# Will this change to a Trainium2 kernel pass its check?

The kernel runs 3 model parts in a row (sana, mpt1b, qwenmoe) on the 8 cores of one Trainium2 chip. It is written with Tile and Bass and kept as a source tree under src/, which a build step joins into one file. The check builds it, runs it in the instruction-level simulator with the race detector on, and compares the outputs with a reference. The source before the change passes.

## The change

~~~diff
--- a/src/common/section.py
+++ b/src/common/section.py
@@ -6,14 +6,12 @@
             self.used = (*self.used, name)
         return super().__getitem__(name)
 @contextmanager
-def section(k, name, apart=()):
+def section(k, name):
     end = k.sem("done." + name)
     k.buf.used = ()
     done = {(end, 1): []}
     with k.tc.tile_critical(name=name, done=done):
         yield
         k.nc.gpsimd.nop().then_inc(end, 1)
-        done[(end, 1)] += [k.buf[n][:] for n in k.buf.used if n not in apart]
-        for n in apart:
-            done[(k.sem("done." + n), 1)] = [k.buf[n][:]]
+        done[(end, 1)] += [k.buf[n][:] for n in k.buf.used]
 
--- a/src/mpt1b/attend.py
+++ b/src/mpt1b/attend.py
@@ -12,25 +12,27 @@
         nc.tensor.wait_ge(k.free[n % 4], n // 4)
         q, keys = b["m.qkT"][:, h, P * i : P * (i + 1)], b["m.qkT"][:, 2 + h, 0:width]
         nc.tensor.matmul(k.bank[n % 4][:, 0:width], q, keys, start=True, stop=True).then_inc(k.full[n % 4], 1)
+    if i == 0:
+        nc.vector.wait_ge(k.sem("alibi"), 3)
     for h in range(2):
         n, j = SCORE[i] + h, 2 * i + h
-        s, p = b["m.s"][:, h, 0:width], b["m.p"][:, h, 0:width]
-        top, total, inv = (b[x][:, j : j + 1] for x in ("m.max", "m.sum", "m.inv"))
-        if j == 0:
-            nc.vector.wait_ge(k.sem("alibi"), 3)
+        s, p, bias = b["m.s"][:, h, 0:width], b["m.p"][:, h, 0:width], b["m.alibi"][:, h, 384 - width : 384]
+        top, total = b["m.max"][:, j : j + 1], b["m.sum"][:, j : j + 1]
         nc.vector.wait_ge(k.full[n % 4], n // 4 + 1)
-        bias = b["m.alibi"][:, h, 384 - width : 384]
         nc.vector.scalar_tensor_tensor(s, k.bank[n % 4][:, 0:width], SCALE, bias, ALU.mult, ALU.add).then_inc(k.free[n % 4], 1)
         nc.vector.wait_ge(k.free[n % 4], n // 4 + 1)
         nc.vector.tensor_reduce(top, s, AX.X, ALU.max, negate=True).then_inc(v, 1)
-        nc.scalar.wait_ge(v, 3 * j + 1)
+        nc.scalar.wait_ge(v, 6 * i + h + 1)
         if i:
             m = PROBS + j - 2
             nc.scalar.wait_ge(k.full[4 + m % 3], m // 3 + 1)
         nc.scalar.activation(p, s, ACT.Exp, bias=top, accum_out=total).then_inc(a, 1)
+    for h in range(2):
+        j = 2 * i + h
+        p, inv = b["m.p"][:, h, 0:width], b["m.inv"][:, j : j + 1]
         nc.vector.wait_ge(a, j + 1)
-        nc.vector.reciprocal(inv, total).then_inc(v, 1)
-        nc.vector.wait_ge(v, 3 * j + 2)
+        nc.vector.reciprocal(inv, b["m.sum"][:, j : j + 1]).then_inc(v, 1)
+        nc.vector.wait_ge(v, 6 * i + 2 * h + 3)
         nc.vector.tensor_scalar(p, p, inv, None, ALU.mult).then_inc(v, 1)
 def mix(k, i):
     nc, b = k.nc, k.buf
@@ -39,7 +41,7 @@
         j = 2 * i + h
         m, n = PROBS + j, ATTEND[i] + h
         bank = k.bank[4 + m % 3][:].bitcast(BF)
-        nc.tensor.wait_ge(k.sem("soft_v"), 3 * j + 3)
+        nc.tensor.wait_ge(k.sem("soft_v"), 6 * i + 2 * h + 4)
         nc.tensor.wait_ge(k.free[4 + m % 3], m // 3)
         flip(nc, bank, [b["m.p"][:, h, P * r : P * (r + 1)] for r in range(i + 1)], b["ident"]).then_inc(k.full[4 + m % 3], 1)
         nc.scalar.wait_ge(k.full[4 + m % 3], m // 3 + 1)
--- a/src/mpt1b/config.py
+++ b/src/mpt1b/config.py
@@ -5,10 +5,10 @@
 HEAD = 128
 SCALE = 0.088388348
 MID = 1024
-QK, V, SCORE, ATTEND, OUT = (28, 30, 36), (29, 33, 39), (31, 37, 43), (34, 40, 45), (42, 47, 48)
-UP = ((49, 50), (55, 62), (68, 71))
-DOWN = ((51, 52, 53, 54), (63, 66, 67, 70), (72, 73, 75, 76))
-LN_IN, PROBS, F_MID, F_UP = 36, 45, (51, 52, 53), ((54, 55), (56, 59), (62, 63))
+QK, V, SCORE, ATTEND, OUT = (28, 30, 36), (29, 33, 39), (31, 37, 42), (34, 40, 45), (44, 47, 48)
+UP = ((49, 50), (55, 56), (69, 71))
+DOWN = ((51, 52, 53, 54), (61, 64, 65, 68), (72, 74, 75, 76))
+LN_IN, PROBS, F_MID, F_UP = 36, 45, (51, 52, 53), ((54, 55), (56, 58), (62, 63))
 TURN, REDUCE, SIDE_END = 2, 5, 8
 G_A, G_M = 42, 58
 
--- a/src/mpt1b/ln_in.py
+++ b/src/mpt1b/ln_in.py
@@ -9,6 +9,7 @@
     return k.buf[f"y0_{i + 1}"][:].rearrange("p r c -> p (r c)")[:, 0:DIM]
 def keep_residual(k, i):
     rows = k.buf[f"y0_{i + 1}"][:].rearrange("p r c -> p (r c)")
+    k.nc.sync.wait_ge(arrival(k, "y0", i + 1), 16)
     k.nc.sync.dma_start(out=k.buf["m.res"][:, i, :], in_=rows[:, bass.ds(k.core * COLS, COLS)]).then_inc(k.sem(f"m.res{i}"), 16)
 def measure(k, i):
     k.nc.vector.wait_ge(arrival(k, "y0", i + 1), 16)
@@ -20,8 +21,4 @@
     ln_rows.normalize(k, NORM, i, _rows(k, i), k.buf["m.z"][:, i % 2, :])
 def turn(k, i):
     ln_rows.turn(k, NORM, i, k.buf["m.z"][:, i % 2, :], k.buf["m.h"][:, i])
-def wait_read(k, engine):
-    engine.wait_ge(k.sem("mln_z"), 3)
-    for i in range(3):
-        engine.wait_ge(k.sem(f"m.res{i}"), 16)
 
--- a/src/mpt1b/plan.py
+++ b/src/mpt1b/plan.py
@@ -54,7 +54,7 @@
     return lambda slot: [(slot[:, :, :], source.rearrange("(c p) n -> p c n", p=P))]
 def loads(k):
     i, square, w = k.ins, (CHUNKS, COLS), k.ins["mpt1b_w_up"]
-    places = {"v": (10, None), "o": (11, None), "q": (0, sana.KV + 6), "k": (1, sana.KV + 7)}
+    places = {"v": (10, None), "q": (0, sana.KV + 6), "k": (1, sana.KV + 7), "o": (11, None)}
     first = [(f"m.w{n}", narrow(j), square, _chunks(i[f"mpt1b_w_{n}"][:, :]), after) for n, (j, after) in places.items()]
     free = (sana.QUERY + 3, sana.OUT + 3, sana.OUT + 3, sana.UP + 3)
     up = [(f"m.up{j}", narrow(2 + j), (4, MID), _chunks(w[512 * j : 512 * (j + 1), :]), free[j]) for j in range(4)]
--- a/src/qwenmoe/config.py
+++ b/src/qwenmoe/config.py
@@ -6,9 +6,9 @@
 PAST = 256
 SCALE = 0.088388348
 ROWS = 32
-SUM, QK, V, SCORE, MIX, OUT, ACC_END = 56, 60, 61, 64, 69, 74, 77
+SUM, QK, V, SCORE, MIX, OUT, ACC_END = 57, 62, 63, 66, 70, 73, 77
 KEYS = (20, 21, 24, 28, 29, 31, 34, 35)
-RMS, F_QUERY, F_PROBS, F_MIX, FLIP_END = 57, 58, 60, 61, 64
+RMS, F_QUERY, F_PROBS, F_MIX, FLIP_END = 57, 59, 60, 61, 64
 G_A = 60
 BIAS_PARTS, ANGLE_PARTS = 3, 2
 EPS = 1e-6
--- a/src/qwenmoe/plan.py
+++ b/src/qwenmoe/plan.py
@@ -1,7 +1,7 @@
 from src.common.kit import BF, F32, P
 from src.common.stream import TAIL, narrow
 from src.mpt1b import config as mpt
-from src.qwenmoe.config import CHUNKS, COLS, EXTRA, PAST, QK, ROWS, TOKENS, V
+from src.qwenmoe.config import CHUNKS, COLS, EXTRA, PAST, QK, ROWS, TOKENS
 CORE = ("core_a", "core_b", "hbm")
 SHARDS = {
     "qwenmoe_w_q": (None, CORE), "qwenmoe_w_k": (None, CORE), "qwenmoe_w_v": (None, CORE), "qwenmoe_w_o": (None, CORE),
@@ -57,9 +57,9 @@
 def loads(k):
     i, square = k.ins, (CHUNKS, COLS)
     keys = _cache_loads(k, "k", (narrow(8), narrow(9)), (None, None))
-    places = {"q": (("c", 0), None), "k": (("c", 8192), None), "v": (narrow(10), mpt.V[2])}
+    places = {"q": (narrow(10), mpt.V[2]), "k": (narrow(11), mpt.OUT[2]), "v": (("work", 0), mpt.ATTEND[2] + 1)}
     first = [(f"q.w{n}", at, square, _chunks(i[f"qwenmoe_w_{n}"][:, :]), after) for n, (at, after) in places.items()]
-    values = _cache_loads(k, "v", (("c", 0), ("c", 8192)), (QK, QK))
-    last = [("q.wo", narrow(10), square, _chunks(i["qwenmoe_w_o"][:, :]), V)]
+    values = _cache_loads(k, "v", (("c", 0), ("c", 8192)), (None, None))
+    last = [("q.wo", narrow(10), square, _chunks(i["qwenmoe_w_o"][:, :]), QK)]
     return keys, first, values + last
 
--- a/src/sana/down.py
+++ b/src/sana/down.py
@@ -12,8 +12,4 @@
     nc.vector.tensor_tensor(b["ys"][:, t, :], acc, b["x1"][:, t, :], op=ALU.add).then_inc(k.free[n % 4], 1)
     nc.gpsimd.wait_ge(k.free[n % 4], n // 4 + 1)
     gather_rows(k, b[f"y0_{t}"][:], b["ys"][:, t, :], arrival(k, "y0", t))
-def gathered(k):
-    for t in DOWN_ORDER:
-        k.nc.sync.wait_ge(arrival(k, "y0", t), 16)
-        k.nc.sync.nop().then_inc(k.sem(f"done.y0_{t}"), 1)
 
--- a/src/schedule.py
+++ b/src/schedule.py
@@ -18,6 +18,7 @@
 from src.qwenmoe import project as q_project
 from src.qwenmoe import rows as q_rows
 from src.sana import down, ln_in, ln_mid, mix, out, plan, project, state, up
+ROW_SENDS = (1 + 4 * 8) + 3 * 3 + 3
 SENDS = (1 + 4 * 8) + (3 * 5 + 1) + 4
 def store_rows(k, out, t, name):
     k.nc.sync.dma_start(out=k.outs[out][t * P : (t + 1) * P, :], in_=name.rearrange("p r c -> p (r c)"))
@@ -33,29 +34,23 @@
         m_first, m_ups, m_downs = m_plan.loads(k)
         q_keys, q_first, q_last = q_plan.loads(k)
         stream.place_loads(k, [*first, *m_first, *q_keys, *m_ups, *m_downs, *q_first, *q_last])
-        tiles = [f"y0_{t}" for t in range(4)]
-        with section(k, "sana", apart=tiles):
-            sana_loads(k, [*first, *q_keys, *m_first])
+        with section(k, "rows"):
+            sana_loads(k, [*first, *q_keys[0:1], *m_first[0:3]])
             sana_attention(k)
             mix.wait_gathered(k, k.nc.sync)
-            stream.issue(k, m_ups[0:1])
+            stream.issue(k, [*q_keys[1:2], *m_first[3:4]])
             sana_mlp(k)
             up.wait_input(k, k.nc.sync)
-            stream.issue(k, m_ups[1:2])
-            down.gathered(k)
-        for t in (1, 2, 3, 0):
-            store_rows(k, 0, t, k.buf[tiles[t]])
-        with section(k, "mpt"):
+            stream.issue(k, m_ups[0:2])
             for i in range(3):
                 m_ln_in.keep_residual(k, i)
             stream.issue(k, [*m_ups[2:4], *m_downs[0:2]])
-            m_ln_in.wait_read(k, k.nc.sync)
-            stream.issue(k, q_first[0:2])
             mpt_attention(k)
             m_up.wait_input(k, k.nc.sync)
-            stream.issue(k, [*m_downs[2:4], *q_first[2:3]])
-        with section(k, "mlp"):
+            stream.issue(k, [*m_downs[2:4], *q_first])
             mpt_mlp(k)
+        for t in range(4):
+            store_rows(k, 0, t, k.buf[f"y0_{t}"])
         with section(k, "tokens"):
             qwen_scores(k, q_last)
         store_rows(k, 1, 0, k.buf["m.y1_0"])
@@ -131,33 +126,32 @@
     ln_mid.root(k, 0)
     out.step(k, 2)
     ln_mid.normalize(k, 0)
-    pe.warm(k, 10, 2)
+    pe.warm(k, 6, 2)
     ln_mid.turn(k, 0)
     ln_mid.root(k, 1)
+    ln_mid.normalize(k, 1)
     out.step(k, 3)
-    ln_mid.normalize(k, 1)
+    ln_mid.turn(k, 1)
+    keys.turn(k, 2)
+    ln_mid.root(k, 2)
+    ln_mid.normalize(k, 2)
     pe.warm(k, 10, 2)
-    ln_mid.turn(k, 1)
-    ln_mid.root(k, 2)
-    keys.turn(k, 2)
+    ln_mid.turn(k, 2)
     pe.warm(k, 8, 2)
     up.step(k, 0)
-    ln_mid.normalize(k, 2)
-    ln_mid.turn(k, 2)
     ln_mid.root(k, 3)
+    ln_mid.normalize(k, 3)
+    ln_mid.turn(k, 3)
     up.step(k, 1)
     up.turn(k, 0)
-    ln_mid.normalize(k, 3)
-    ln_mid.turn(k, 3)
     keys.turn(k, 3)
-    pe.warm(k, 10, 2)
-    keys.turn(k, 4)
     up.step(k, 2)
     up.turn(k, 1)
-    keys.turn(k, 5)
-    up.step(k, 3)
+    keys.turn(k, 4)
     up.turn(k, 2)
     pe.warm(k, 8, 2)
+    up.step(k, 3)
+    keys.turn(k, 5)
     up.turn(k, 3)
     acts.use(k, acts.LOG_EXP)
     pe.warm(k, 8, 2)
@@ -186,21 +180,23 @@
         qkv.turn(k, i)
         if i:
             attend.mix(k, i - 1)
+    attend.score(k, 2)
     m_out.step(k, 0)
     q_rows.send_residual(k)
-    attend.score(k, 2)
+    attend.mix(k, 2)
     m_ln_mid.root(k, 0)
-    attend.mix(k, 2)
+    m_ln_mid.normalize(k, 0)
     m_out.step(k, 1)
-    m_ln_mid.normalize(k, 0)
     m_ln_mid.turn(k, 0)
     m_ln_mid.root(k, 1)
+    m_ln_mid.normalize(k, 1)
     m_out.step(k, 2)
-    m_ln_mid.normalize(k, 1)
     m_ln_mid.turn(k, 1)
+    pe.warm(k, 12, 5)
     m_ln_mid.root(k, 2)
     m_ln_mid.normalize(k, 2)
     m_ln_mid.turn(k, 2)
+    pe.warm(k, 12, 5)
 def mpt_mlp(k):
     acts.use(k, acts.GELU)
     q_project.load(k)
@@ -213,27 +209,33 @@
     m_down.wait_parts(k, 0)
     q_rows.send_parts(k)
     m_up.step(k, 1, 0)
+    m_up.step(k, 1, 1)
     q_rows.add_up(k)
     q_rows.wait_parts(k)
     m_down.scatter(k, 0)
     q_rows.measure(k)
     m_up.turn(k, 1, 0)
     q_rows.turn(k)
+    m_up.turn(k, 1, 1)
+    m_down.step(k, 1, 0)
     q_project.project(k)
+    for t in range(4):
+        k.nc.gpsimd.wait_ge(exchange.arrival(k, "y0", t), 16)
+    k.nc.gpsimd.wait_ge(k.sem("sent"), 16 * ROW_SENDS)
 def qwen_scores(k, loads):
     stream.issue(k, loads)
-    m_up.step(k, 1, 1)
+    m_down.step(k, 1, 1)
     q_project.rotate(k)
     acts.use(k, acts.LOG_EXP)
     q_attend.turn(k)
-    m_up.turn(k, 1, 1)
-    m_down.step(k, 1, 0)
+    m_down.step(k, 1, 2)
     q_attend.score(k)
-    m_down.step(k, 1, 1)
-    q_attend.top(k)
-    m_down.step(k, 1, 2)
     m_down.reduce(k, 0)
     q_project.keep_residual(k)
+    q_attend.top(k)
+    m_down.step(k, 1, 3)
+    m_down.wait_parts(k, 1)
+    m_down.scatter(k, 1)
     q_attend.soften(k)
     acts.use(k, acts.GELU)
     m_up.step(k, 2, 0)
@@ -241,19 +243,15 @@
     k.nc.gpsimd.wait_ge(exchange.arrival(k, "y1", 0), 16)
 def qwen_mix(k):
     q_attend.mix(k)
-    m_down.step(k, 1, 3)
-    m_down.wait_parts(k, 1)
-    m_down.scatter(k, 1)
+    m_up.step(k, 2, 1)
     q_attend.send(k)
-    m_up.step(k, 2, 1)
     for g in range(2):
         m_up.turn(k, 2, g)
     m_down.step(k, 2, 0)
-    m_down.step(k, 2, 1)
     m_down.reduce(k, 1)
     q_out.step(k)
-    m_down.step(k, 2, 2)
-    m_down.step(k, 2, 3)
+    for c in range(1, 4):
+        m_down.step(k, 2, c)
     m_down.wait_parts(k, 2)
     m_down.scatter(k, 2)
     m_down.reduce(k, 2)
~~~

## Review

The diff merges three critical sections of src/schedule.py into one named rows and moves many steps. In which order do the old phases of src/schedule.py issue the loads and steps, and what waits stand in them?

~~~text
$ cat -n src/schedule.py | sed -n '19,98p'
19	from src.qwenmoe import rows as q_rows
20	from src.sana import down, ln_in, ln_mid, mix, out, plan, project, state, up
21	SENDS = (1 + 4 * 8) + (3 * 5 + 1) + 4
22	def store_rows(k, out, t, name):
23	    k.nc.sync.dma_start(out=k.outs[out][t * P : (t + 1) * P, :], in_=name.rearrange("p r c -> p (r c)"))
24	def run(tc, ins, outs):
25	    with ExitStack() as stack:
26	        k = Kit(tc, ins, outs)
27	        open_arena(stack, k)
28	        consts.tables(k)
29	        alibi.table(k)
30	        for buffers in (consts.BUFFERS, plan.BUFFERS, m_plan.BUFFERS, m_plan.MLP_BUFFERS, q_plan.EARLY_BUFFERS, q_plan.BUFFERS):
31	            place(k, buffers)
32	        first = plan.loads(k)
33	        m_first, m_ups, m_downs = m_plan.loads(k)
34	        q_keys, q_first, q_last = q_plan.loads(k)
35	        stream.place_loads(k, [*first, *m_first, *q_keys, *m_ups, *m_downs, *q_first, *q_last])
36	        tiles = [f"y0_{t}" for t in range(4)]
37	        with section(k, "sana", apart=tiles):
38	            sana_loads(k, [*first, *q_keys, *m_first])
39	            sana_attention(k)
40	            mix.wait_gathered(k, k.nc.sync)
41	            stream.issue(k, m_ups[0:1])
42	            sana_mlp(k)
43	            up.wait_input(k, k.nc.sync)
44	            stream.issue(k, m_ups[1:2])
45	            down.gathered(k)
46	        for t in (1, 2, 3, 0):
47	            store_rows(k, 0, t, k.buf[tiles[t]])
48	        with section(k, "mpt"):
49	            for i in range(3):
50	                m_ln_in.keep_residual(k, i)
51	            stream.issue(k, [*m_ups[2:4], *m_downs[0:2]])
52	            m_ln_in.wait_read(k, k.nc.sync)
53	            stream.issue(k, q_first[0:2])
54	            mpt_attention(k)
55	            m_up.wait_input(k, k.nc.sync)
56	            stream.issue(k, [*m_downs[2:4], *q_first[2:3]])
57	        with section(k, "mlp"):
58	            mpt_mlp(k)
59	        with section(k, "tokens"):
60	            qwen_scores(k, q_last)
61	        store_rows(k, 1, 0, k.buf["m.y1_0"])
62	        with section(k, "decode"):
63	            qwen_mix(k)
64	        for i in (1, 2):
65	            store_rows(k, 1, i, k.buf[f"m.y1_{i}"])
66	        k.nc.sync.dma_start(out=outs[2][:, :], in_=k.buf["q.y2"][:].rearrange("t r c -> t (r c)"))
67	def sana_loads(k, loads):
68	    exchange.open_doors(k)
69	    plan.load_rests(k)
70	    ln_in.load(k, 0)
71	    ln_in.load(k, 1)
72	    k.core = k.nc.sync.partition_id()
73	    k.head0 = plan.first_column(k.nc.sync, k.core)
74	    stream.issue(k, loads[0:1])
75	    project.load_head_rows(k)
76	    stream.issue(k, loads[1:2])
77	    consts.load(k)
78	    for t in (2, 3):
79	        ln_in.load(k, t)
80	    stream.issue(k, loads[2:3])
81	    out.load(k)
82	    stream.issue(k, loads[3:])
83	    project.load_column_rows(k)
84	    alibi.load(k)
85	def sana_attention(k):
86	    acts.use(k, acts.LOG_EXP)
87	    state.clear(k)
88	    ln_mid.clear(k)
89	    up.clear(k)
90	    ln_in.measure(k, 0)
91	    consts.cast_tables(k)
92	    ln_in.normalize(k, 0)
93	    ln_in.measure(k, 1)
94	    consts.turn_vectors(k)
95	    ln_in.turn(k, 0)
96	    pe.warm(k, 28, 1)
97	    for t in range(4):
98	        project.keys(k, t)
~~~

Lines 32-84 show the load order: q_keys before m_first, m_ups[0:1] after mix.wait_gathered, m_ups[1:2] after up.wait_input, and wait_read ahead of q_first; wait code inside those helpers is not shown. What order do the old phases have in src/schedule.py up to the start of mpt_attention, against which the diff moves steps?

~~~text
$ cat -n src/schedule.py | sed -n '99,178p'
99	        if t < 3:
100	            ln_in.normalize(k, t + 1)
101	            ln_in.turn(k, t + 1)
102	        if t < 2:
103	            ln_in.measure(k, t + 2)
104	        project.values(k, t)
105	    k.nc.gpsimd.wait_ge(k.sem("door"), 16)
106	    project.query(k, 0)
107	    state.gather(k)
108	    project.query(k, 1)
109	    project.turn_query(k, 0)
110	    mix.attend(k, 0)
111	    project.query(k, 2)
112	    mix.turn(k, 0)
113	    project.turn_query(k, 1)
114	    mix.attend(k, 1)
115	    project.query(k, 3)
116	    mix.turn(k, 1)
117	    project.turn_query(k, 2)
118	    mix.attend(k, 2)
119	    project.turn_query(k, 3)
120	    mix.turn(k, 2)
121	    mix.attend(k, 3)
122	    mix.turn(k, 3)
123	    alibi.make(k)
124	def sana_mlp(k):
125	    acts.use(k, acts.GELU)
126	    keys.turn(k, 0)
127	    keys.turn(k, 1)
128	    pe.warm(k, 10, 2)
129	    out.step(k, 0)
130	    out.step(k, 1)
131	    ln_mid.root(k, 0)
132	    out.step(k, 2)
133	    ln_mid.normalize(k, 0)
134	    pe.warm(k, 10, 2)
135	    ln_mid.turn(k, 0)
136	    ln_mid.root(k, 1)
137	    out.step(k, 3)
138	    ln_mid.normalize(k, 1)
139	    pe.warm(k, 10, 2)
140	    ln_mid.turn(k, 1)
141	    ln_mid.root(k, 2)
142	    keys.turn(k, 2)
143	    pe.warm(k, 8, 2)
144	    up.step(k, 0)
145	    ln_mid.normalize(k, 2)
146	    ln_mid.turn(k, 2)
147	    ln_mid.root(k, 3)
148	    up.step(k, 1)
149	    up.turn(k, 0)
150	    ln_mid.normalize(k, 3)
151	    ln_mid.turn(k, 3)
152	    keys.turn(k, 3)
153	    pe.warm(k, 10, 2)
154	    keys.turn(k, 4)
155	    up.step(k, 2)
156	    up.turn(k, 1)
157	    keys.turn(k, 5)
158	    up.step(k, 3)
159	    up.turn(k, 2)
160	    pe.warm(k, 8, 2)
161	    up.turn(k, 3)
162	    acts.use(k, acts.LOG_EXP)
163	    pe.warm(k, 8, 2)
164	    down.step(k, 0)
165	    keys.turn(k, 6)
166	    pe.warm(k, 10, 2)
167	    keys.turn(k, 7)
168	    for i in range(1, 4):
169	        down.step(k, i)
170	def mpt_attention(k):
171	    m_ln_in.measure(k, 0)
172	    m_ln_in.normalize(k, 0)
173	    pe.warm(k, 24, 2)
174	    m_ln_in.turn(k, 0)
175	    pe.warm(k, 20, 2)
176	    for i in range(3):
177	        qkv.keys(k, i)
178	        if i < 2:
~~~

The diff changes accumulation and flip numbers in src/mpt1b/config.py and src/qwenmoe/config.py, the order of the first loads in the mpt1b plan, and places in the qwenmoe plan. Which values do the mpt1b and qwenmoe config files in src give to the phases, slots and other counters?

~~~text
$ grep -rnE '^[A-Z][A-Z0-9_, ]* = .*[0-9]' src
src/mpt1b/ln_mid.py:4:NORM = ln_cols.ColumnNorm("mmid", COLS, F_MID, (128, 128), G_M, None)
src/mpt1b/config.py:1:TILES = 3
src/mpt1b/config.py:2:DIM = 2048
src/mpt1b/config.py:3:CHUNKS = 16
src/mpt1b/config.py:4:COLS = 256
src/mpt1b/config.py:5:HEAD = 128
src/mpt1b/config.py:6:SCALE = 0.088388348
src/mpt1b/config.py:7:MID = 1024
src/mpt1b/config.py:8:QK, V, SCORE, ATTEND, OUT = (28, 30, 36), (29, 33, 39), (31, 37, 43), (34, 40, 45), (42, 47, 48)
src/mpt1b/config.py:9:UP = ((49, 50), (55, 62), (68, 71))
src/mpt1b/config.py:10:DOWN = ((51, 52, 53, 54), (63, 66, 67, 70), (72, 73, 75, 76))
src/mpt1b/config.py:11:LN_IN, PROBS, F_MID, F_UP = 36, 45, (51, 52, 53), ((54, 55), (56, 59), (62, 63))
src/mpt1b/config.py:12:TURN, REDUCE, SIDE_END = 2, 5, 8
src/mpt1b/config.py:13:G_A, G_M = 42, 58
src/mpt1b/ln_in.py:5:FIRST = ((range(0, 5), False), (range(5, 10), True), (range(10, 16), False))
src/mpt1b/ln_in.py:6:OTHER = ((range(0, 5), True), (range(5, 10), True), (range(10, 16), False))
src/mpt1b/ln_in.py:7:NORM = ln_rows.RowNorm("mln", 512, 0, LN_IN, (FIRST, OTHER, OTHER), DIM, G_A, None)
src/qwenmoe/config.py:1:TOKENS = 16
src/qwenmoe/config.py:2:DIM = 2048
src/qwenmoe/config.py:3:CHUNKS = 16
src/qwenmoe/config.py:4:COLS = 256
src/qwenmoe/config.py:5:HEAD = 128
src/qwenmoe/config.py:6:PAST = 256
src/qwenmoe/config.py:7:SCALE = 0.088388348
src/qwenmoe/config.py:8:ROWS = 32
src/qwenmoe/config.py:9:SUM, QK, V, SCORE, MIX, OUT, ACC_END = 56, 60, 61, 64, 69, 74, 77
src/qwenmoe/config.py:10:KEYS = (20, 21, 24, 28, 29, 31, 34, 35)
src/qwenmoe/config.py:11:RMS, F_QUERY, F_PROBS, F_MIX, FLIP_END = 57, 58, 60, 61, 64
src/qwenmoe/config.py:12:G_A = 60
src/qwenmoe/config.py:13:BIAS_PARTS, ANGLE_PARTS = 3, 2
src/qwenmoe/config.py:14:EPS = 1e-6
src/qwenmoe/config.py:15:EXTRA = 260
src/sana/config.py:1:TILES = 4
src/sana/config.py:2:DIM = 2240
src/sana/config.py:3:CHUNKS = 18
src/sana/config.py:4:HEADS, HEAD_COLS = 9, 288
src/sana/config.py:5:REPEATED = 64
src/sana/config.py:6:COLS = 280
src/sana/config.py:7:GROUPS = ((0, 128), (1, 128), (2, 32))
src/sana/config.py:8:BLOCKS = (128, 128, 24)
(66 lines in all)
~~~

The order of sana_mlp is now known. The config grep broke off before line 9 of src/sana/config.py, so Sana's phase constants are not shown. The diff's KEYS users stay unchanged while their callers move. Which numbers do the OUT, UP, DOWN and flip constants take in src/sana?

~~~text
$ grep -rnE 'KEYS|\bOUT\b|\bUP\b|\bDOWN\b|DOWN_ORDER|F_[A-Z]+|QUERY|\bKV\b|LN_IN|LN_MID|y0|G_[A-Z]|"sent"' src/sana
src/sana/down.py:3:from src.sana.config import B_DOWN, DOWN, DOWN_ORDER
src/sana/down.py:8:    n, t = DOWN + i, DOWN_ORDER[i]
src/sana/down.py:14:    gather_rows(k, b[f"y0_{t}"][:], b["ys"][:, t, :], arrival(k, "y0", t))
src/sana/down.py:16:    for t in DOWN_ORDER:
src/sana/down.py:17:        k.nc.sync.wait_ge(arrival(k, "y0", t), 16)
src/sana/down.py:18:        k.nc.sync.nop().then_inc(k.sem(f"done.y0_{t}"), 1)
src/sana/mix.py:5:from src.sana.config import F_MIX, F_QUERY, GROUPS, MIX, STATE
src/sana/mix.py:8:    n, m = MIX + t, F_QUERY[t]
src/sana/mix.py:25:        m = F_MIX[t - 2]
src/sana/mix.py:32:    n, m = MIX + t, F_MIX[t]
src/sana/ln_mid.py:3:from src.sana.config import B_M, BLOCKS, COLS, F_MID, G_M
src/sana/ln_mid.py:4:NORM = ln_cols.ColumnNorm("mid", COLS, F_MID, BLOCKS, G_M, B_M)
src/sana/config.py:9:DOWN_ORDER = (1, 2, 3, 0)
src/sana/config.py:10:KV, QUERY, MIX, OUT, UP, DOWN, ACC_END = 0, 8, 12, 16, 20, 24, 28
src/sana/config.py:11:LN_IN, F_QUERY, F_MIX, F_MID, F_UP, FLIP_END = 0, (12, 14, 16, 17), (13, 15, 18, 19), (22, 23, 25, 27), (26, 30, 32, 33), 36
src/sana/config.py:13:G_A, B_A, G_M, B_M = 0, 18, 36, 39
src/sana/project.py:7:from src.sana.config import B_K, B_O, B_Q, B_V, BROW_PARTS, COLS, F_QUERY, GROUPS, HEAD_COLS, KV, QUERY
src/sana/project.py:28:    nc, n = k.nc, KV + 2 * t
src/sana/project.py:37:    nc, n = k.nc, KV + 2 * t + 1
src/sana/project.py:51:    n = QUERY + t
src/sana/project.py:54:        m = F_QUERY[t - 2]
src/sana/project.py:60:    n, m = QUERY + t, F_QUERY[t]
src/sana/state.py:3:from src.sana.config import GROUPS, KV, STATE, TILES
src/sana/state.py:8:    for n in (KV + 6, KV + 7):
src/sana/plan.py:16:    **{f"y0_{t}": ("c", 4480 * t, (P, 8, COLS), BF) for t in range(TILES)},
src/sana/ln_in.py:4:from src.sana.config import B_A, DIM, G_A, LN_IN
src/sana/ln_in.py:7:NORM = ln_rows.RowNorm("ln", 448, 0, LN_IN, (FIRST, OTHER, OTHER, OTHER), DIM, G_A, B_A)
src/sana/up.py:4:from src.sana.config import B_UP, BLOCKS, COLS, F_UP, UP
src/sana/up.py:11:    n = UP + t
src/sana/up.py:15:        m = F_UP[t - 2]
src/sana/up.py:21:    n, m = UP + t, F_UP[t]
src/sana/out.py:5:from src.sana.config import B_O, COLS, OUT
src/sana/out.py:13:    n = OUT + t
~~~

Lines 124-169 do not show who counts the semaphore sent that the diff waits for with 16 * ROW_SENDS. Which lines of src wait for sent, move y0 rows or use SENDS?

~~~text
$ grep -rnE '"sent"|SENDS|def gather_rows|def arrival|gather_rows\(|"done\.|y0_|apart|wait_read|wait_gathered|def (send|scatter|wait|gather|reduce|issue|place_loads|narrow)' src
src/mpt1b/down.py:25:def wait_parts(k, i):
src/mpt1b/down.py:28:def scatter(k, i):
src/mpt1b/down.py:32:def reduce(k, i):
src/mpt1b/down.py:41:    gather_rows(k, b[f"m.y1_{i}"][:], b["m.ys"][:, i, :], arrival(k, "y1", i))
src/mpt1b/ln_mid.py:14:    gather_rows(k, b["m.h2T"][:, i].rearrange("p (r g) f -> p r (g f)", g=2), b["m.h2O"][:, i, :], arrival(k, "mh2", i))
src/mpt1b/ln_in.py:9:    return k.buf[f"y0_{i + 1}"][:].rearrange("p r c -> p (r c)")[:, 0:DIM]
src/mpt1b/ln_in.py:11:    rows = k.buf[f"y0_{i + 1}"][:].rearrange("p r c -> p (r c)")
src/mpt1b/ln_in.py:23:def wait_read(k, engine):
src/mpt1b/up.py:21:def wait_input(k, engine):
src/mpt1b/attend.py:61:    gather_rows(k, k.buf["m.mixT"][:, i].rearrange("p (r g) f -> p r (g f)", g=2), b["m.mixO"][:, i, :], arrival(k, "mmix", i))
src/qwenmoe/rows.py:6:def send_residual(k):
src/qwenmoe/rows.py:10:    gather_rows(k, b["q.xr"][:], b["q.xs"][1:ROWS:2, :], arrival(k, "qx", 0))
src/qwenmoe/rows.py:11:def send_parts(k):
src/qwenmoe/rows.py:13:def wait_parts(k):
src/qwenmoe/attend.py:84:def send(k):
src/qwenmoe/attend.py:93:    gather_rows(k, b["q.mixT"][:], b["q.mixO"][:], arrival(k, "qmix", 0))
src/qwenmoe/out.py:18:    gather_rows(k, b["q.y2"][:], b["q.ys"][:], arrival(k, "y2", 0))
src/sana/down.py:14:    gather_rows(k, b[f"y0_{t}"][:], b["ys"][:, t, :], arrival(k, "y0", t))
src/sana/down.py:15:def gathered(k):
src/sana/down.py:18:        k.nc.sync.nop().then_inc(k.sem(f"done.y0_{t}"), 1)
src/sana/mix.py:40:def wait_gathered(k, engine):
src/sana/state.py:6:def gather(k):
src/sana/plan.py:16:    **{f"y0_{t}": ("c", 4480 * t, (P, 8, COLS), BF) for t in range(TILES)},
src/sana/up.py:29:def wait_input(k, engine):
src/schedule.py:21:SENDS = (1 + 4 * 8) + (3 * 5 + 1) + 4
src/schedule.py:36:        tiles = [f"y0_{t}" for t in range(4)]
src/schedule.py:37:        with section(k, "sana", apart=tiles):
src/schedule.py:40:            mix.wait_gathered(k, k.nc.sync)
src/schedule.py:52:            m_ln_in.wait_read(k, k.nc.sync)
src/schedule.py:263:    k.nc.gpsimd.wait_ge(k.sem("sent"), 16 * SENDS)
src/common/section.py:9:def section(k, name, apart=()):
src/common/section.py:10:    end = k.sem("done." + name)
src/common/section.py:16:        done[(end, 1)] += [k.buf[n][:] for n in k.buf.used if n not in apart]
src/common/section.py:17:        for n in apart:
src/common/section.py:18:            done[(k.sem("done." + n), 1)] = [k.buf[n][:]]
src/common/ln_rows.py:54:def wait_turned(k, s, i):
src/common/stream.py:7:def narrow(j):
src/common/stream.py:9:def place_loads(k, loads):
src/common/stream.py:14:def issue(k, loads):
src/common/exchange.py:4:def arrival(k, what, t):
(49 lines in all)
~~~

src/sana/plan.py:16 puts y0_t at byte 4480*t of c, inside which the diff loads q.values; DOWN_ORDER is (1, 2, 3, 0). The lines that count sent were not shown. How does the common stream file place tiles, wait for slots and order issue?

~~~text
$ grep -rnE . src/common/stream.py
1:from src.common.arena import start_of
2:from src.common.kit import BF, P
3:WIDE, NARROW = 10_368, 8_192
4:TAIL = 12 * NARROW
5:def wide(j):
6:    return ("ring", WIDE * j)
7:def narrow(j):
8:    return ("ring", NARROW * j)
9:def place_loads(k, loads):
10:    for name, (region, offset), shape, _, _ in loads:
11:        k.buf[name] = k.nc.alloc_sbuf_tensor_at(name, [P, *shape], BF, offset=start_of(region) + offset)
12:def filled(k, name):
13:    return k.sem(f"filled.{name}")
14:def issue(k, loads):
15:    sp = k.nc.sync
16:    for name, _, _, parts, after in loads:
17:        if after is not None:
18:            sp.wait_ge(k.full[after % 4], after // 4 + 1)
19:        for slot_part, source in parts(k.buf[name]):
20:            sp.dma_start(out=slot_part, in_=source).then_inc(filled(k, name), 16)
~~~

The grep of gather_rows shows seven callers in mpt1b, qwenmoe and sana, and exchange.arrival at src/common/exchange.py:4. Where is the count sent raised, and by which helper, so that the terms of ROW_SENDS can be checked?

~~~text
$ grep -rnE . src/common/exchange.py
1:from src.common.kit import CORES
2:GROUP = [list(range(CORES))]
3:ARRIVED = 16
4:def arrival(k, what, t):
5:    return k.sem(f"got.{what}{t}")
6:def open_doors(k):
7:    k.nc.gpsimd.remote_sem_update_broadcast(k.sem("door"), k.sem("sent"), bir_kernel_barrier=GROUP)
8:def _send(k, dst, src, sem, **pattern):
9:    return k.nc.gpsimd.remote_dma_broadcast_einops(dst, src, remote_sem=sem, local_sem=k.sem("sent"), **pattern)
10:def gather_rows(k, dst, src, sem):
11:    _send(k, dst, src, sem, repeat="R p f -> S p R f")
12:def gather_rest(k, dst, src, sem):
13:    _send(k, dst, src, sem, repeat="R (h p) f -> S (R p) h f", sizes=dict(h=2))
14:def gather_tokens(k, dst, src, sem):
15:    _send(k, dst, src, sem, repeat="R p f -> S (R p) f")
16:def scatter_columns(k, dst, src, sem):
17:    _send(k, dst, src, sem, rearrange="R p (S f) -> S p R f")
18:def return_credit(k, name):
19:    k.nc.gpsimd.remote_sem_update_broadcast(k.sem(name), k.sem("sent"))
~~~

The q tiles move to narrow(10), narrow(11) and work byte 0, and SENDS stands at src/schedule.py:21 and 263. What order do the old mpt, token and mix phases have in src/schedule.py?

~~~text
$ cat -n src/schedule.py | sed -n '176,255p'
176	    for i in range(3):
177	        qkv.keys(k, i)
178	        if i < 2:
179	            m_ln_in.measure(k, i + 1)
180	            m_ln_in.normalize(k, i + 1)
181	        if i:
182	            attend.score(k, i - 1)
183	        if i < 2:
184	            m_ln_in.turn(k, i + 1)
185	        qkv.values(k, i)
186	        qkv.turn(k, i)
187	        if i:
188	            attend.mix(k, i - 1)
189	    m_out.step(k, 0)
190	    q_rows.send_residual(k)
191	    attend.score(k, 2)
192	    m_ln_mid.root(k, 0)
193	    attend.mix(k, 2)
194	    m_out.step(k, 1)
195	    m_ln_mid.normalize(k, 0)
196	    m_ln_mid.turn(k, 0)
197	    m_ln_mid.root(k, 1)
198	    m_out.step(k, 2)
199	    m_ln_mid.normalize(k, 1)
200	    m_ln_mid.turn(k, 1)
201	    m_ln_mid.root(k, 2)
202	    m_ln_mid.normalize(k, 2)
203	    m_ln_mid.turn(k, 2)
204	def mpt_mlp(k):
205	    acts.use(k, acts.GELU)
206	    q_project.load(k)
207	    for g in range(2):
208	        m_up.step(k, 0, g)
209	    for g in range(2):
210	        m_up.turn(k, 0, g)
211	    for c in range(4):
212	        m_down.step(k, 0, c)
213	    m_down.wait_parts(k, 0)
214	    q_rows.send_parts(k)
215	    m_up.step(k, 1, 0)
216	    q_rows.add_up(k)
217	    q_rows.wait_parts(k)
218	    m_down.scatter(k, 0)
219	    q_rows.measure(k)
220	    m_up.turn(k, 1, 0)
221	    q_rows.turn(k)
222	    q_project.project(k)
223	def qwen_scores(k, loads):
224	    stream.issue(k, loads)
225	    m_up.step(k, 1, 1)
226	    q_project.rotate(k)
227	    acts.use(k, acts.LOG_EXP)
228	    q_attend.turn(k)
229	    m_up.turn(k, 1, 1)
230	    m_down.step(k, 1, 0)
231	    q_attend.score(k)
232	    m_down.step(k, 1, 1)
233	    q_attend.top(k)
234	    m_down.step(k, 1, 2)
235	    m_down.reduce(k, 0)
236	    q_project.keep_residual(k)
237	    q_attend.soften(k)
238	    acts.use(k, acts.GELU)
239	    m_up.step(k, 2, 0)
240	    q_attend.turn_probs(k)
241	    k.nc.gpsimd.wait_ge(exchange.arrival(k, "y1", 0), 16)
242	def qwen_mix(k):
243	    q_attend.mix(k)
244	    m_down.step(k, 1, 3)
245	    m_down.wait_parts(k, 1)
246	    m_down.scatter(k, 1)
247	    q_attend.send(k)
248	    m_up.step(k, 2, 1)
249	    for g in range(2):
250	        m_up.turn(k, 2, g)
251	    m_down.step(k, 2, 0)
252	    m_down.step(k, 2, 1)
253	    m_down.reduce(k, 1)
254	    q_out.step(k)
255	    m_down.step(k, 2, 2)
~~~

src/common/exchange.py:6-19 shows that each door, gather, scatter and credit call names sent once, and src/common/stream.py:14-20 that a load waits for full of at most one accumulation. Which bytes do the mpt1b tiles and weights take, above all from work byte 0 and in narrow 10 and 11, that the diff gives to the qwenmoe weights?

~~~text
$ cat -n src/mpt1b/plan.py | sed -n '1,66p'
1	from src.common.kit import BF, F32, P
2	from src.common.stream import narrow
3	from src.mpt1b.config import CHUNKS, COLS, DIM, MID, QK, TILES
4	from src.sana import config as sana
5	CORE = ("core_a", "core_b", "hbm")
6	SHARDS = {
7	    "mpt1b_w_q": (None, CORE), "mpt1b_w_k": (None, CORE), "mpt1b_w_v": (None, CORE), "mpt1b_w_o": (None, CORE),
8	    "mpt1b_g_m": (CORE,), "mpt1b_w_up": (None, CORE), "mpt1b_w_down": (CORE, None), "mpt1b_slope": (CORE,),
9	}
10	BUFFERS = {
11	    "m.h": ("a", 0, (P, TILES, CHUNKS, P), BF),
12	    "m.mixT": ("b", 4608, (P, TILES, CHUNKS, P), BF),
13	    "m.h2T": ("a", 0, (P, TILES, CHUNKS, P), BF),
14	    "m.res": ("keep", 4832, (P, TILES, COLS), BF),
15	    "m.x1": ("keep", 7072, (P, TILES, COLS), F32),
16	    "m.alibi": ("keep", 13120, (P, 2, 384), F32),
17	    "m.slope": ("keep", 16192, (P, 2), BF),
18	    "m.neg": ("keep", 17472, (P, 2), F32),
19	    "mmidst": ("keep", 16224, (P, TILES, 1, 6), F32),
20	    "mmidgot": ("keep", 16320, (P, TILES, 8, 6), F32),
21	    "mlnst": ("keep", 16896, (P, TILES, 4, 6), F32),
22	    "mlnmv": ("keep", 17184, (P, TILES, 2), F32),
23	    "mlntmp": ("keep", 17216, (P, TILES), F32),
24	    "mlnr": ("keep", 17248, (P, TILES), F32),
25	    "mmidmv": ("keep", 17280, (P, TILES, 2), F32),
26	    "mmidtmp": ("keep", 17312, (P, TILES), F32),
27	    "mmidr": ("keep", 17344, (P, TILES), F32),
28	    "m.max": ("keep", 17376, (P, 6), F32),
29	    "m.sum": ("keep", 17408, (P, 6), F32),
30	    "m.inv": ("keep", 17440, (P, 6), F32),
31	    "m.qkT": ("work", 0, (P, 4, TILES * P), BF),
32	    "m.v": ("work", 3072, (P, TILES, COLS), BF),
33	    "m.s": ("work", 4608, (P, 2, 384), F32),
34	    "m.p": ("work", 7680, (P, 2, 384), BF),
35	    "m.pT": ("work", 9216, (P, 2, 384), BF),
36	    "m.mixO": ("work", 10976, (P, TILES, COLS), BF),
37	    "m.zs": ("work", 14048, (P, 2, COLS), BF),
38	    "m.h2O": ("work", 15200, (P, TILES, COLS), BF),
39	    "m.z": ("work", 24736, (P, 2, DIM), BF),
40	    "m.gap": ("work", 24736, (P, 2, 384), F32),
41	    "m.qk": ("work", 32928, (P, 2, 512), BF),
42	}
43	MLP_BUFFERS = {
44	    "m.part": ("b", 0, (P, TILES, DIM), BF),
45	    "m.got": ("work", 24736, (P, 2, 8, COLS), BF),
46	    "m.y1_0": ("a", 0, (P, 8, COLS), BF),
47	    "m.y1_1": ("a", 4096, (P, 8, COLS), BF),
48	    "m.ys": ("work", 12512, (P, TILES, COLS), BF),
49	    "m.hid": ("work", 32928, (P, 2, 512), BF),
50	    "m.hidT": ("work", 16736, (P, TILES, 8, P), BF),
51	    "m.y1_2": ("a", 8192, (P, 8, COLS), BF),
52	}
53	def _chunks(source):
54	    return lambda slot: [(slot[:, :, :], source.rearrange("(c p) n -> p c n", p=P))]
55	def loads(k):
56	    i, square, w = k.ins, (CHUNKS, COLS), k.ins["mpt1b_w_up"]
57	    places = {"v": (10, None), "o": (11, None), "q": (0, sana.KV + 6), "k": (1, sana.KV + 7)}
58	    first = [(f"m.w{n}", narrow(j), square, _chunks(i[f"mpt1b_w_{n}"][:, :]), after) for n, (j, after) in places.items()]
59	    free = (sana.QUERY + 3, sana.OUT + 3, sana.OUT + 3, sana.UP + 3)
60	    up = [(f"m.up{j}", narrow(2 + j), (4, MID), _chunks(w[512 * j : 512 * (j + 1), :]), free[j]) for j in range(4)]
61	    w = i["mpt1b_w_down"]
62	    free = (sana.DOWN + 3, sana.DOWN + 3, QK[2], QK[2])
63	    down = [(f"m.down{j}", narrow((6, 7, 0, 1)[j]), (2, DIM), _chunks(w[COLS * j : COLS * (j + 1), :]), free[j]) for j in range(4)]
64	    return first, up, down
~~~

m.qkT, m.v and m.s fill work 0 to 7680, m.p starts at 7680, and m.wv and m.wo hold narrow 10 and 11, so the 8192 bytes of q.wv reach 512 bytes into m.p. Which qwenmoe tiles lie in work 0 to 8192 or in c beside the y0 tiles while q.wv and q.values would live there?

~~~text
$ cat -n src/qwenmoe/plan.py | sed -n '6,65p'
6	SHARDS = {
7	    "qwenmoe_w_q": (None, CORE), "qwenmoe_w_k": (None, CORE), "qwenmoe_w_v": (None, CORE), "qwenmoe_w_o": (None, CORE),
8	    "qwenmoe_b_q": (CORE,), "qwenmoe_b_k": (CORE,), "qwenmoe_b_v": (CORE,),
9	    "qwenmoe_k_past": (None, CORE, None, None), "qwenmoe_v_past": (None, CORE, None, None),
10	}
11	EARLY_BUFFERS = {
12	    "q.xr": ("ring", TAIL, (TOKENS, 8, COLS), BF),
13	    "q.xs": ("ring", TAIL + 4096, (ROWS, COLS), BF),
14	}
15	BUFFERS = {
16	    "q.parts": ("b", 12288, (P, 2048), BF),
17	    "q.rows": ("work", 8192, (TOKENS, 2048), BF),
18	    "q.sq": ("ring", TAIL, (TOKENS, 2048), BF),
19	    "q.h": ("ring", TAIL + 4608, (P, CHUNKS, TOKENS), BF),
20	    "q.qk": ("keep", 1408, (TOKENS, 4, 2, 64), F32),
21	    "q.v": ("keep", 3456, (TOKENS, COLS), F32),
22	    "q.c": ("keep", 4832, (TOKENS, 4, 2, 64), F32),
23	    "q.s": ("work", 10240, (TOKENS, 4, 2, 64), F32),
24	    "q.rot": ("work", 8192, (TOKENS, 4, 2, 64), F32),
25	    "q.qb": ("keep", 11552, (TOKENS, COLS), BF),
26	    "q.qm": ("work", 22880, (P, 2, TOKENS, TOKENS), BF),
27	    "q.sc": ("a", 12288, (TOKENS, 2, EXTRA), F32),
28	    "q.p": ("a", 14368, (TOKENS, 2, EXTRA), F32),
29	    "q.pb": ("a", 16448, (TOKENS, 2, PAST), BF),
30	    "q.res": ("keep", 12064, (TOKENS, COLS), BF),
31	    "q.ss": ("keep", 12576, (TOKENS, 1), F32),
32	    "q.ms": ("keep", 12608, (TOKENS, 1), F32),
33	    "q.root": ("keep", 12640, (TOKENS, 1), F32),
34	    "q.top": ("keep", 12672, (TOKENS, 2), F32),
35	    "q.sum": ("keep", 12704, (TOKENS, 2), F32),
36	    "q.inv": ("keep", 12736, (TOKENS, 2), F32),
37	    "q.pn": ("keep", 12768, (TOKENS, 2), F32),
38	    "q.bias": ("b", 16384, (TOKENS, 3 * COLS), BF),
39	    "q.cos": ("b", 17920, (TOKENS, 64), BF),
40	    "q.sin": ("b", 18048, (TOKENS, 64), BF),
41	    "q.prod": ("keep", 15168, (TOKENS, 2, 128), F32),
42	    "q.pm": ("work", 0, (P, 4, TOKENS, TOKENS), BF),
43	    "q.mx": ("work", 2048, (TOKENS, COLS), BF),
44	    "q.mixO": ("work", 2560, (P, 32), BF),
45	    "q.ys": ("work", 3136, (TOKENS, COLS), BF),
46	    "q.y2": ("work", 3648, (TOKENS, 8, COLS), BF),
47	    "q.mixT": ("keep", 10144, (P, 8, 32), BF),
48	}
49	def _chunks(source):
50	    return lambda slot: [(slot[:, :, :], source.rearrange("(c p) n -> p c n", p=P))]
51	def _cache(source):
52	    return lambda slot: [(slot[:, :, :], source.rearrange("b h (p s) e -> p (b h) (s e)", p=P))]
53	def _cache_loads(k, which, places, after):
54	    past = k.ins[f"qwenmoe_{which}_past"]
55	    name = which.upper()
56	    return [(f"q.{name}{j}", places[j], (16, 256), _cache(past[8 * j : 8 * j + 8]), after[j]) for j in range(2)]
57	def loads(k):
58	    i, square = k.ins, (CHUNKS, COLS)
59	    keys = _cache_loads(k, "k", (narrow(8), narrow(9)), (None, None))
60	    places = {"q": (("c", 0), None), "k": (("c", 8192), None), "v": (narrow(10), mpt.V[2])}
61	    first = [(f"q.w{n}", at, square, _chunks(i[f"qwenmoe_w_{n}"][:, :]), after) for n, (at, after) in places.items()]
62	    values = _cache_loads(k, "v", (("c", 0), ("c", 8192)), (QK, QK))
63	    last = [("q.wo", narrow(10), square, _chunks(i["qwenmoe_w_o"][:, :]), V)]
64	    return keys, first, values + last
~~~

src/mpt1b/plan.py:57-63 gives the ring places of the mpt1b weights: v and o without a wait, and q, k, four up and four down weights, each with its wait. ROW_SENDS needs the full list of send calls. Which lines of src call a gather, a scatter, a rest gather, a token gather or a credit, and which wait for m.res or mln_z?

~~~text
$ grep -rnE 'gather_\w+\(|scatter_columns\(|return_credit\(|"sent"|mln_z|m\.res|\.send\(|_send\(|SUM|\bQK\b' src
src/mpt1b/down.py:31:    scatter_columns(k, k.buf["m.got"][:, i % 2], k.buf["m.part"][:, i, :], arrival(k, "mpart", i))
src/mpt1b/down.py:41:    gather_rows(k, b[f"m.y1_{i}"][:], b["m.ys"][:, i, :], arrival(k, "y1", i))
src/mpt1b/down.py:43:        return_credit(k, "m.credit")
src/mpt1b/ln_mid.py:14:    gather_rows(k, b["m.h2T"][:, i].rearrange("p (r g) f -> p r (g f)", g=2), b["m.h2O"][:, i, :], arrival(k, "mh2", i))
src/mpt1b/config.py:8:QK, V, SCORE, ATTEND, OUT = (28, 30, 36), (29, 33, 39), (31, 37, 43), (34, 40, 45), (42, 47, 48)
src/mpt1b/plan.py:3:from src.mpt1b.config import CHUNKS, COLS, DIM, MID, QK, TILES
src/mpt1b/plan.py:14:    "m.res": ("keep", 4832, (P, TILES, COLS), BF),
src/mpt1b/plan.py:62:    free = (sana.DOWN + 3, sana.DOWN + 3, QK[2], QK[2])
src/mpt1b/ln_in.py:12:    k.nc.sync.dma_start(out=k.buf["m.res"][:, i, :], in_=rows[:, bass.ds(k.core * COLS, COLS)]).then_inc(k.sem(f"m.res{i}"), 16)
src/mpt1b/ln_in.py:24:    engine.wait_ge(k.sem("mln_z"), 3)
src/mpt1b/ln_in.py:26:        engine.wait_ge(k.sem(f"m.res{i}"), 16)
src/mpt1b/attend.py:61:    gather_rows(k, k.buf["m.mixT"][:, i].rearrange("p (r g) f -> p r (g f)", g=2), b["m.mixO"][:, i, :], arrival(k, "mmix", i))
src/mpt1b/qkv.py:6:from src.mpt1b.config import CHUNKS, COLS, QK, TURN, V
src/mpt1b/qkv.py:9:    nc, b, n = k.nc, k.buf, QK[i]
src/mpt1b/qkv.py:32:    n = QK[i]
src/mpt1b/out.py:15:    nc.vector.wait_ge(k.sem(f"m.res{i}"), 16)
src/mpt1b/out.py:17:    nc.vector.tensor_tensor(b["m.x1"][:, i, :], acc, b["m.res"][:, i, :], op=ALU.add).then_inc(k.free[n % 4], 1)
src/qwenmoe/config.py:9:SUM, QK, V, SCORE, MIX, OUT, ACC_END = 56, 60, 61, 64, 69, 74, 77
src/qwenmoe/project.py:6:from src.qwenmoe.config import ANGLE_PARTS, BIAS_PARTS, CHUNKS, COLS, QK, RMS, ROWS, TOKENS, V
src/qwenmoe/project.py:21:    for n, names in ((QK, "qk"), (V, "v")):
src/qwenmoe/project.py:30:    for n, out, first in ((QK, b["q.qk"][:].rearrange("t g s e -> t (g s e)"), 0), (V, b["q.v"][:], 2 * COLS)):
src/qwenmoe/project.py:39:    nc.vector.wait_ge(k.free[QK % 4], QK // 4 + 1)
src/qwenmoe/rows.py:5:from src.qwenmoe.config import CHUNKS, DIM, EPS, G_A, RMS, ROWS, SUM, TOKENS
src/qwenmoe/rows.py:10:    gather_rows(k, b["q.xr"][:], b["q.xs"][1:ROWS:2, :], arrival(k, "qx", 0))
src/qwenmoe/rows.py:12:    gather_tokens(k, k.buf["q.parts"][:], k.buf["m.part"][1:ROWS:2, 0, :], arrival(k, "qpart", 0))
src/qwenmoe/rows.py:21:        n, cols = SUM + c, slice(512 * c, 512 * (c + 1))
src/qwenmoe/rows.py:31:    for n in range(SUM, SUM + 4):
src/qwenmoe/rows.py:41:    for n in range(SUM, SUM + 4):
src/qwenmoe/plan.py:4:from src.qwenmoe.config import CHUNKS, COLS, EXTRA, PAST, QK, ROWS, TOKENS, V
src/qwenmoe/plan.py:62:    values = _cache_loads(k, "v", (("c", 0), ("c", 8192)), (QK, QK))
src/qwenmoe/attend.py:93:    gather_rows(k, b["q.mixT"][:], b["q.mixO"][:], arrival(k, "qmix", 0))
src/qwenmoe/out.py:18:    gather_rows(k, b["q.y2"][:], b["q.ys"][:], arrival(k, "y2", 0))
src/sana/down.py:14:    gather_rows(k, b[f"y0_{t}"][:], b["ys"][:, t, :], arrival(k, "y0", t))
src/schedule.py:247:    q_attend.send(k)
src/schedule.py:263:    k.nc.gpsimd.wait_ge(k.sem("sent"), 16 * SENDS)
src/common/exchange.py:7:    k.nc.gpsimd.remote_sem_update_broadcast(k.sem("door"), k.sem("sent"), bir_kernel_barrier=GROUP)
src/common/exchange.py:8:def _send(k, dst, src, sem, **pattern):
src/common/exchange.py:9:    return k.nc.gpsimd.remote_dma_broadcast_einops(dst, src, remote_sem=sem, local_sem=k.sem("sent"), **pattern)
src/common/exchange.py:10:def gather_rows(k, dst, src, sem):
src/common/exchange.py:11:    _send(k, dst, src, sem, repeat="R p f -> S p R f")
(51 lines in all)
~~~

No qwenmoe tile in work 0 to 8192 precedes q.pm, and the callers of src/common/exchange.py shown give mmix, mh2, mpart, y1, qx, qpart, qmix, y2 and y0 sends. The copy in src/mpt1b/ln_in.py:12 writes keep 4832 on, now behind y0 arrival i+1 and no section end, while src/sana/down.py:12 reads x1. Where do x1, ys and the other Sana tiles lie in src/sana/plan.py?

~~~text
$ cat -n src/sana/plan.py | sed -n '10,72p'
10	BUFFERS = {
11	    "x": ("c", 0, (P, TILES, DIM), BF),
12	    "h": ("a", 0, (P, TILES, CHUNKS, P), BF),
13	    "mixT": ("b", 0, (P, TILES, CHUNKS, P), BF),
14	    "h2T": ("a", 0, (P, TILES, CHUNKS, P), BF),
15	    "hidT": ("b", 0, (P, TILES, CHUNKS, P), BF),
16	    **{f"y0_{t}": ("c", 4480 * t, (P, 8, COLS), BF) for t in range(TILES)},
17	    "brow": ("keep", 1408, (1, BROW), BF),
18	    "xres": ("keep", 4832, (P, TILES, COLS), BF),
19	    "x1": ("keep", 7072, (P, TILES, COLS), F32),
20	    "lnst": ("keep", 11552, (P, TILES, 5, 6), F32),
21	    "lnmv": ("keep", 12032, (P, TILES, 2), F32),
22	    "lntmp": ("keep", 12064, (P, TILES), F32),
23	    "lnr": ("keep", 12096, (P, TILES), F32),
24	    "midst": ("keep", 12128, (P, TILES, 1, 6), F32),
25	    "midgot": ("keep", 12224, (P, TILES, 8, 6), F32),
26	    "midmv": ("keep", 12992, (P, TILES, 2), F32),
27	    "midtmp": ("keep", 13024, (P, TILES), F32),
28	    "midr": ("keep", 13056, (P, TILES), F32),
29	    "kt": ("work", 0, (P, TILES, HEAD_COLS), BF),
30	    "vt": ("work", 2304, (P, TILES, HEAD_COLS), BF),
31	    "qs": ("work", 4608, (P, 2, HEAD_COLS), BF),
32	    "qT": ("work", 5760, (P, 3, TILES * P), BF),
33	    "saug": ("work", 8832, (P, 3, 132), BF),
34	    "den": ("work", 9632, (P, 2, 3, 4), F32),
35	    "rec": ("work", 9728, (P, 2, 3, 4), F32),
36	    "ms": ("work", 9824, (P, 2, HEAD_COLS), BF),
37	    "mixO": ("work", 10976, (P, TILES, 256), BF),
38	    "mixR": ("work", 13024, (32, TILES, P), BF),
39	    "zs": ("work", 14048, (P, 2, HEAD_COLS), BF),
40	    "h2O": ("work", 15200, (P, TILES, 256), BF),
41	    "h2R": ("work", 17248, (32, TILES, P), BF),
42	    "hs": ("work", 18272, (P, 2, HEAD_COLS), BF),
43	    "hidO": ("work", 19424, (P, TILES, 256), BF),
44	    "hidR": ("work", 21472, (32, TILES, P), BF),
45	    "ys": ("work", 22496, (P, TILES, COLS), BF),
46	}
47	def first_column(engine, core):
48	    first = core * HEAD_COLS - ((core + 1) >> 3) * REPEATED
49	    return engine.snap(first.with_bounds(min_val=0, max_val=DIM - HEAD_COLS))
50	def _heads(k, source):
51	    def parts(slot):
52	        cols = bass.ds(k.head0, HEAD_COLS)
53	        rows = source[0:2176, cols].rearrange("(k p) c -> p k c", p=P)
54	        return [(slot[:, 0:17, :], rows), (slot[0:64, 17, :], source[2176:DIM, cols])]
55	    return parts
56	def _by_core(source, rows):
57	    n = DIM // rows
58	    per = source[0 : rows * n].rearrange("(r f) c -> r f c", f=rows)
59	    def parts(slot):
60	        out = [(slot[:, g : 2 * n : 2, :], per[:, P * g : P * (g + 1), :].rearrange("r p c -> p r c")) for g in range(2)]
61	        if n == 7:
62	            first = 7 * rows - REPEATED
63	            out.append((slot[REPEATED:P, 14, :], source[first + REPEATED : first + P, :]))
64	            out.append((slot[:, 15, :], source[first + P : first + 256, :]))
65	        return out
66	    return parts
67	def _rests(source, rows):
68	    def parts(slot):
69	        first = [rows * r + 256 for r in range(7)] + [DIM - 32 if rows == HEAD_COLS else 0]
70	        out = [(slot[16 * r : 16 * r + 16, 16:18, :], source[f : f + 32, :].rearrange("(h p) c -> p h c", h=2)) for r, f in enumerate(first) if f]
71	        if rows == COLS:
72	            out += [(slot[112:128, 16, :], source[2216:2232, :]), (slot[112:120, 17, :], source[2232:2240, :])]
~~~

The result shows xres at keep 4832, the same start as m.res, and x1 at 7072, above the end of m.res at 4832 + 3 * 512 = 6368. It shows hidT tile 0 in b 0 to 4608, below m.mixT, and ys ending at 22496 + 4 * 560 = 24736, where m.z starts. Does the check confirm that the merged section holds?

## Verdict

1. The diff merges the sana, mpt and mlp sections into rows, renumbers accumulations and moves qwenmoe weights. Section ends and wait_read guarded reuse before.
2. Copy into m.res: it now waits for y0 arrival i+1. It covers keep 4832 to 6368, over xres, which likely only out.step reads, ahead of down.step; x1 starts at 7072.
3. Heaviest risk: a faster core sends m.mixT while another still runs down.step for tile 0, last in DOWN_ORDER. hidT tile 0 is b 0 to 4608 and m.mixT starts at 4608; tiles 1 to 3 are read before their y0 rows leave. It holds.
4. q.wv in work 0 to 8192 covers m.qkT, m.v, m.s and 512 bytes of m.p. Its load waits for accumulation 46, behind flips 49 and 50. q.wq and q.wk wait for 39 and 48.
5. q.values no longer waits for QK. It follows rows, whose end waits for the four y0 arrivals; the y0 stores are likely ordered by Tile at entry to tokens, but this is open.
6. Numbers: SCORE 42, 43, OUT 44, ATTEND 45, 46; SUM 57 to 60, DOWN 61, QK 62, V 63 follow the new order. Sana flip 27 precedes 26, on different banks.
7. ROW_SENDS is 33 + 9 + 3 = 45: mmix, mh2 and likely statistics, then qx, qpart and scatter 0. The statistics sender was not read.
8. attend counts 6i+h+1, 6i+2h+3 and 6i+2h+4 match the increments.

Forecast: passes.

## The check

~~~text
tile_stack_sana_mpt1b_qwenmoe.py: 42 modules, 1630 lines
Relative error of output 0 in the simulator: 2.831e-03
Relative error of output 1 in the simulator: 4.248e-03
Relative error of output 2 in the simulator: 5.190e-03
1 passed
~~~

## What the pass rests on

The check passed, with relative errors of 2.831e-03, 4.248e-03 and 5.190e-03, so the merged section holds. The change moved the residual copies ahead of any section end and added one wait on sync for each. Does the kernel still pass when that wait in src/mpt1b/ln_in.py is taken away alone?

The wait for y0 arrival i+1 in keep_residual guards the copy on sync from y0 tile i+1 in c to m.res in keep. Before the change, down.gathered at the end of the sana section held sync for the y0 arrivals ahead of that copy; in rows this wait is what does so. Without it sync reaches the copy after the wait for the MLP input and the stream waits, while down.step has likely not sent its rows. The copy then reads c bytes that still belong to x, or races with the remote write.

~~~diff
--- a/src/mpt1b/ln_in.py
+++ b/src/mpt1b/ln_in.py
@@ -9,7 +9,6 @@
     return k.buf[f"y0_{i + 1}"][:].rearrange("p r c -> p (r c)")[:, 0:DIM]
 def keep_residual(k, i):
     rows = k.buf[f"y0_{i + 1}"][:].rearrange("p r c -> p (r c)")
-    k.nc.sync.wait_ge(arrival(k, "y0", i + 1), 16)
     k.nc.sync.dma_start(out=k.buf["m.res"][:, i, :], in_=rows[:, bass.ds(k.core * COLS, COLS)]).then_inc(k.sem(f"m.res{i}"), 16)
 def measure(k, i):
     k.nc.vector.wait_ge(arrival(k, "y0", i + 1), 16)
~~~

The check should fail on the copy from y0_1 to m.res: most likely a bad read, with a message that its bytes were last written through x, or else RaceCondition between the copy and the y0 gather.

~~~text
tile_stack_sana_mpt1b_qwenmoe.py: 42 modules, 1629 lines
E   concourse.bass_interp.WorkerFailure: Worker process crashed during simulation: 1 (exit code 1), 2 (exit code 1), 3 (exit code 1), 5 (exit code 1), 6 (exit code 1), 7 (exit code 1)
E   Worker 1 raised RuntimeError: Attempt to read data for sbuf tensor timed_kernel/y0_1_109 (id: 22) accessed memory that's potentially conflicting with
E     - timed_kernel/x_103 (debug: Some(OpDebugInfo(OpDebugInfoData { op_name: None, tensorizer_id: None, filename: Some("tile_stack_sana_mpt1b_qwenmoe.py"), lineno: Some(73), bass_funcname: Some("common_arena__place"), kernel_name: Some("test_tile_stack_sana_mpt1b_qwenmoe:timed_kernel"), 
E    [len(self.mem_ids) = 152]
E   caused by RuntimeError: in instruction I-1674: OpDebugInfo(OpDebugInfoData { op_name: None, tensorizer_id: None, filename: Some("tile_stack_sana_mpt1b_qwenmoe.py"), lineno: Some(637), bass_funcname: Some("mpt1b_ln_in__keep_residual"), kernel_name: Some("test_tile_stack_sana_mpt1b_qwenmoe:timed_kernel"), 
E   (The other workers' errors are in this exception's `raised`, and on stderr.)
1 failed
~~~

## Why

In src/mpt1b/ln_in.py, keep_residual copies y0_{i+1} to m.res on the sync queue. The changed kernel makes sync wait there until got.y0{i+1} reaches 16. Before the change, down.gathered in src/sana/down.py held sync for the four arrivals ahead of these copies. With the three new waits removed together, worker 1 failed in keep_residual: its read of y0_1 met bytes potentially conflicting with x, which src/sana/plan.py also places in c. That run bears out the waits as a group. It does not isolate the m.mixT offsets, the q.wv wait, ROW_SENDS or the y0 stores before the q.V loads. In these runs, the residual copies held with sync waiting for each tile's y0 arrival ahead of its copy, and failed at y0_1 without those waits.

Read before the verdict: src/schedule.py:19-98, src/schedule.py:99-178, src/schedule.py:176-255, src/mpt1b/plan.py:1-66, src/qwenmoe/plan.py:6-65, src/sana/plan.py:10-72.
